# Will this change to a Trainium2 kernel pass its check?

The kernel runs 3 model parts in a row (switch, bloom560, glmedge) on the 8 cores of one Trainium2 chip. It is written with Tile and Bass and kept as a source tree under src/, which a build step joins into one file. The check builds it, runs it in the instruction-level simulator with the race detector on, and compares the outputs with a reference. The source before the change passes.

## The change

~~~diff
--- a/src/bloom560/attention.py
+++ b/src/bloom560/attention.py
@@ -33,16 +33,15 @@
         out = self.k.a.mix2[64 * (g % 2) : 64 * (g % 2) + 64, :, 64 * (g // 2) : 64 * (g // 2) + 64]
         return out.rearrange("p s (b j) -> p b s j", b=2), turned.rearrange("p (b s j) -> p b s j", b=2, s=8)
 def attention(k, loads):
-    one, two = Projection(k, 0, (0, 1, 2, 3)), Projection(k, 1, (3, 1, 1, 3))
+    one, two = Projection(k, 0, (0, 1, 5, 7)), Projection(k, 1, (3, 1, 1, 3))
     one.project(K)
     one.project(Q)
     one.project(V)
-    one.turn()
     def keys():
         two.project(K, one.ticks[K])
         k.pe.wait(k.nc.sync, k.pe.n)
         loads()
     Attention(k, (one, two)).run({
-        3: keys, 4: lambda: two.project(Q, one.ticks[TURNED]), 5: lambda: two.project(V, two.ticks[K]), 6: lambda: two.turn(two.ticks[Q]),
+        1: one.turn, 3: keys, 4: lambda: two.project(Q), 5: lambda: two.project(V, two.ticks[K]), 6: lambda: two.turn(two.ticks[Q]),
     })
 
--- a/src/switch/attention.py
+++ b/src/switch/attention.py
@@ -3,9 +3,9 @@
 class Attention(Units):
     units = [(0, i, 1024) for i in range(8)] + [(1, i, 1024) for i in range(4)]
     on_dve = (1, 3, 5, 7, 9)
-    def __init__(self, k, values):
+    def __init__(self, k):
         super().__init__(k)
-        a, self.values = k.a, values
+        a = k.a
         self.key, self.v = a.k1, a.v1
         self.s, self.p, self.pt, self.nat, self.negm, self.rec, self.back = a.s1, a.p1, a.pt1, a.nat1, a.negm1, a.rec1, a.flip
     def mix(self, u):
@@ -27,5 +27,6 @@
         counter.wait(k.nc.tensor, tick)
     for ticket in bias:
         k.nc.vector.wait_ge(*ticket)
-    Attention(k, values).run()
+    units = Attention(k)
+    units.run({0: lambda: setattr(units, "values", values())})
 
--- a/src/switch/sections.py
+++ b/src/switch/sections.py
@@ -48,11 +48,11 @@
         r0, terms = front.rstd(k, 0, last)
         k.pool.wait(nc.tensor, filled)
         warm(k, 3, 8)
+        keys = qkv.project(k, 1, 0, ready, folded)
         rb = front.rows(k, 0, terms)
         for i in (4, 5):
             front.square(k, got_x, i, last)
         k.pool.wait(nc.vector, zeros)
-        keys = qkv.project(k, 1, 0, ready, folded)
         k.act.wait(nc.tensor, rb)
         queries = qkv.project(k, 0, 0, ready, folded)
         k.act.wait(nc.vector, rb)
@@ -72,9 +72,9 @@
         qkv.scale(k, 1, 1, keys)
         qkv.scale(k, 0, 1, queries)
         queries = qkv.query_b(k)
-        v0 = qkv.project_v(k, 0, folded_v, r0, ones, ready[6])
-        v1 = qkv.project_v(k, 1, folded_v, r1, ones, ready[7])
-        attention.attention(k, [(k.dve, queries), (k.pool, late)], v1, got_b)
+        qkv.project_v(k, 0, folded_v, r0, ones, ready[6])
+        values = lambda: qkv.project_v(k, 1, folded_v, r1, ones, ready[7])
+        attention.attention(k, [(k.dve, queries), (k.pool, late)], values, got_b)
         nc.vector.wait_ge(*got_m)
         k.dve(nc.vector.tensor_copy(a.gm1f[:], a.gm1[:]))
         constants.build_rows(k, late)
~~~

## Review

The diff changes the number tuple given to the first Projection and the turn order in src/bloom560/attention.py, the late projection of values in src/switch/attention.py, and the order of keys and rows in src/switch/sections.py. Which files make up src/?

~~~text
$ wc -l src/*
    1 src/NAME
   47 src/bloom560/attention.py
    4 src/bloom560/config.py
   22 src/bloom560/front.py
   36 src/bloom560/load.py
   35 src/bloom560/mlp.py
   49 src/bloom560/outproj.py
   23 src/bloom560/plan.py
   57 src/bloom560/prepare.py
   34 src/bloom560/qkv.py
   66 src/bloom560/sections.py
  206 src/build.py
   40 src/common/arena.py
   16 src/common/columns.py
   44 src/common/constants.py
   48 src/common/exchange.py
   25 src/common/kernel.py
   16 src/common/norm.py
   32 src/common/order.py
   92 src/common/softmax.py
   21 src/common/stream.py
   14 src/common/warm.py
    3 src/glmedge/config.py
   32 src/glmedge/front.py
   13 src/glmedge/load.py
   67 src/glmedge/mlp.py
   16 src/glmedge/plan.py
   21 src/glmedge/sections.py
   29 src/main.py
   33 src/schedule.py
   30 src/switch/attention.py
   12 src/switch/combine.py
    6 src/switch/config.py
   69 src/switch/experts.py
   48 src/switch/fallback.py
   48 src/switch/front.py
   23 src/switch/load.py
   47 src/switch/outproj.py
   43 src/switch/plan.py
   56 src/switch/qkv.py
   68 src/switch/route.py
  120 src/switch/sections.py
 1712 total
~~~

The list shows the files of src/, with src/bloom560/attention.py at 47 lines. What do its lines say about Projection and its index tuple?

~~~text
$ cat -n src/bloom560/attention.py | sed -n '1,47p'
1	from src.bloom560.qkv import K, Q, TURNED, V, Projection
2	from src.common.softmax import WIDE, Units
3	class Attention(Units):
4	    units = [(h, i, 128 * i + 128) for c in range(2) for h in range(2) for i in range(4 * c, 4 * c + 4)]
5	    on_dve = (1, 3, 5, 7, 9, 11, 13)
6	    columns = WIDE
7	    def __init__(self, k, projections):
8	        super().__init__(k)
9	        a, self.projections = k.a, projections
10	        self.key, self.v = a.k2, a.v2
11	        self.s, self.p, self.pt, self.nat, self.negm, self.rec, self.back = a.s2, a.p2, a.pt2, a.nat2, a.negm2, a.rec2, a.ident
12	    def wait_for(self, c, *what):
13	        for m in what:
14	            for counter, tick in self.projections[c].ticks[m]:
15	                counter.wait(self.k.nc.tensor, tick)
16	    def score(self, u):
17	        if u % 8 == 0:
18	            self.wait_for(u // 8, Q, K)
19	        if u == 8:
20	            self.wait_for(1, V, TURNED)
21	        super().score(u)
22	    def mix(self, u):
23	        if u % 8 == 0:
24	            self.wait_for(u // 8, TURNED)
25	        super().mix(u)
26	    def q(self, head, tile):
27	        return (self.k.a.qb2 if head else self.k.a.qa2)[:, 128 * tile : 128 * tile + 128]
28	    def bias(self, head, tile, n):
29	        return self.k.a.alibi2[:, head, 1024 - n : 1024]
30	    def weights(self, p, j):
31	        return p[:, 128 * j : 128 * j + 128]
32	    def sent(self, g, turned):
33	        out = self.k.a.mix2[64 * (g % 2) : 64 * (g % 2) + 64, :, 64 * (g // 2) : 64 * (g // 2) + 64]
34	        return out.rearrange("p s (b j) -> p b s j", b=2), turned.rearrange("p (b s j) -> p b s j", b=2, s=8)
35	def attention(k, loads):
36	    one, two = Projection(k, 0, (0, 1, 2, 3)), Projection(k, 1, (3, 1, 1, 3))
37	    one.project(K)
38	    one.project(Q)
39	    one.project(V)
40	    one.turn()
41	    def keys():
42	        two.project(K, one.ticks[K])
43	        k.pe.wait(k.nc.sync, k.pe.n)
44	        loads()
45	    Attention(k, (one, two)).run({
46	        3: keys, 4: lambda: two.project(Q, one.ticks[TURNED]), 5: lambda: two.project(V, two.ticks[K]), 6: lambda: two.turn(two.ticks[Q]),
47	    })
~~~

The list shows src/common/softmax.py at 92 lines, a likely home of Units. What does each unit wait for?

~~~text
$ cat -n src/common/softmax.py | sed -n '1,80p'
1	from src.common.arena import BF
2	from src.common.kernel import ACTF, ALU, chain
3	NARROW = ((slice(0, 65), slice(0, 64), 64), (slice(65, 130), slice(0, 64), 64))
4	WIDE = ((slice(0, 128), slice(0, 64), 64), (slice(2, 130), slice(63, 127), 127))
5	class Units:
6	    key = v = s = p = pt = nat = negm = rec = back = None
7	    units = on_dve = ()
8	    columns = NARROW
9	    def __init__(self, k):
10	        self.k, self.t = k, {}
11	    def score(self, u):
12	        k, nc, (head, tile, n) = self.k, self.k.nc, self.units[u]
13	        if u >= 2:
14	            k.dve.wait(nc.tensor, self.t["max", u - 2])
15	        out = k.a.bank(2 * (u % 2), 2)
16	        for x in range(0, n, 512):
17	            last = nc.tensor.matmul(out[:, x : min(n, x + 512)], self.q(head, tile), self.key[:, x : min(n, x + 512)], start=True, stop=True)
18	        self.t["score", u] = k.pe(last)
19	    def maximum(self, u):
20	        k, v, (head, tile, n) = self.k, self.k.nc.vector, self.units[u]
21	        k.pe.wait(v, self.t["score", u])
22	        if u >= 2:
23	            k.act.wait(v, self.t["exp", u - 2])
24	        self.t["max", u] = k.dve(v.tensor_tensor_reduce(
25	            out=self.s[:, u % 2, 0:n], in0=k.a.bank(2 * (u % 2), 2)[:, 0:n], in1=self.bias(head, tile, n), scale=-1.0, scalar=3.0e38,
26	            op0=ALU.add, op1=ALU.min, accum_out=self.negm[:, u : u + 1],
27	        ))
28	    def exp(self, u):
29	        k, s, n = self.k, self.k.nc.scalar, self.units[u][2]
30	        k.dve.wait(s, self.t["max", u])
31	        if u >= 2:
32	            k.pe.wait(s, self.t["turn", u - 2])
33	        self.t["exp", u] = k.act(s.activation(self.p[:, u % 2, 0:n], self.s[:, u % 2, 0:n], ACTF.Exp, bias=self.negm[:, u : u + 1], scale=-1.0))
34	    def turn(self, u):
35	        k, nc, n = self.k, self.k.nc, self.units[u][2]
36	        k.act.wait(nc.tensor, self.t["exp", u])
37	        if u >= 2:
38	            counter, tick = self.t["copy", u - 2]
39	            counter.wait(nc.tensor, tick)
40	        for j in range(n // 128):
41	            last = nc.tensor.transpose(k.a.bank(4 + u % 2, dtype=BF)[:, 128 * j : 128 * j + 128], self.weights(self.p[:, u % 2, :], j), k.a.ident[:])
42	        self.t["turn", u] = k.pe(last)
43	    def copy(self, u):
44	        k, nc, n = self.k, self.k.nc, self.units[u][2]
45	        eng, c, copy = (nc.vector, k.dve, nc.vector.tensor_copy) if u in self.on_dve else (nc.scalar, k.act, nc.scalar.copy)
46	        k.pe.wait(eng, self.t["turn", u])
47	        if u >= 2:
48	            k.pe.wait(eng, self.t["mix", u - 2])
49	        self.t["copy", u] = c, c(copy(self.pt[:, u % 2, 0:n], k.a.bank(4 + u % 2, dtype=BF)[:, 0:n]))
50	    def mix(self, u):
51	        k, nc, (head, _, n) = self.k, self.k.nc, self.units[u]
52	        counter, tick = self.t["copy", u]
53	        counter.wait(nc.tensor, tick)
54	        if u % 4 == 0 and u >= 8:
55	            k.dve.wait(nc.tensor, self.t["sent", u // 4 - 2])
56	        taken = self.columns[head][0]
57	        out, v = k.a.bank(6 + u // 4 % 2)[:, 128 * (u % 4) :][:, 0 : taken.stop - taken.start], self.v[:].rearrange("p j h e -> p j (h e)")
58	        self.t["mix", u] = k.pe(chain(nc, out, ((self.pt[:, u % 2, 128 * j : 128 * j + 128], v[:, j, taken]) for j in range(n // 128))))
59	    def normalize(self, g):
60	        k, v, (_, own, total) = self.k, self.k.nc.vector, self.columns[self.units[4 * g][0]]
61	        out = k.a.bank(6 + g % 2).rearrange("p (u e) -> p u e", u=4)
62	        k.pe.wait(v, self.t["mix", 4 * g + 3])
63	        k.dve.wait(v, k.dve(v.reciprocal(self.rec[:, 0:4], out[:, :, total])))
64	        self.t["nat", g] = k.dve(v.tensor_tensor(self.nat[:], out[:, :, own], self.rec[:, 0:4].unsqueeze(2).broadcast_to([128, 4, 64]), op=ALU.mult))
65	    def send(self, g):
66	        k, nc = self.k, self.k.nc
67	        k.dve.wait(nc.tensor, self.t["nat", g])
68	        turned = k.a.bank(6 + g % 2, dtype=BF)[0:64, 0:512]
69	        for u in range(4):
70	            last = nc.tensor.transpose(turned[:, 128 * u : 128 * u + 128], self.nat[:, u, :], self.back[:])
71	        k.pe.wait(nc.vector, k.pe(last))
72	        out, in_ = self.sent(g, turned)
73	        self.t["sent", g] = k.dve(nc.vector.tensor_copy(out, in_))
74	    def run(self, beside=None):
75	        n = len(self.units)
76	        for step in range(n + 5):
77	            if step < n:
78	                self.score(step)
79	                self.maximum(step)
80	            if 1 <= step <= n:
~~~

Units uses banks 0 to 3 for scores, 4 and 5 for turns, 6 and 7 for mixes and sends. Lines up to 80 did not show where hooks run. Where within a step are they called?

~~~text
$ cat -n src/common/softmax.py | sed -n '74,92p'
74	    def run(self, beside=None):
75	        n = len(self.units)
76	        for step in range(n + 5):
77	            if step < n:
78	                self.score(step)
79	                self.maximum(step)
80	            if 1 <= step <= n:
81	                self.exp(step - 1)
82	            if 2 <= step <= n + 1:
83	                self.turn(step - 2)
84	                self.copy(step - 2)
85	            if 3 <= step <= n + 2:
86	                self.mix(step - 3)
87	            if step % 4 == 3 and step >= 7:
88	                self.normalize(step // 4 - 1)
89	            if step % 4 == 0 and step >= 8:
90	                self.send(step // 4 - 2)
91	            if step in (beside or {}):
92	                beside[step]()
~~~

The bloom560 attention takes Projection from src/bloom560/qkv.py. What do project and turn wait for there, and which banks does the index tuple select?

~~~text
$ cat -n src/bloom560/qkv.py | sed -n '1,34p'
1	from src.bloom560.config import KIN
2	from src.common.arena import BF
3	from src.common.kernel import ACTF, ALU, chain
4	Q, K, V, TURNED = range(4)
5	class Projection:
6	    def __init__(self, k, c, banks):
7	        self.k, self.c, self.banks, self.ticks = k, c, banks, {}
8	    def project(self, m, free=()):
9	        k, a, c, nc, v, s = self.k, self.k.a, self.c, self.k.nc, self.k.nc.vector, self.k.nc.scalar
10	        z = (a.zall2_1 if c else a.zall2_0)[:].rearrange("p r k (b j) -> p k b r j", b=2)
11	        for counter, tick in free:
12	            counter.wait(nc.tensor, tick)
13	        cols, bank, head_a, head_b = slice(512 * c, 512 * c + 512), a.bank(self.banks[m]), slice(0, 64), slice(64, 128)
14	        k.pe.wait(s, k.pe(chain(nc, bank.rearrange("p (b r j) -> p b r j", b=2, r=8), ((a.wqkv2[:, i, m, :], z[:, i, :, :, :]) for i in range(KIN)))))
15	        if m == V:
16	            self.ticks[V] = [(k.act, k.act(s.activation(a.vt2[:, cols], bank, ACTF.Identity, bias=a.bias2[:, 2:3])))]
17	            return
18	        k.pe.wait(v, k.pe.n)
19	        if m == K:
20	            self.ticks[K] = [(k.dve, k.dve(v.tensor_scalar(a.k2[:, cols], bank, a.bias2[:, 1:2], None, op0=ALU.add)))]
21	            return
22	        one = k.act(s.activation(a.qa2[head_a, cols], bank[head_a, :], ACTF.Identity, bias=a.bias2[head_a, 3:4], scale=0.125))
23	        two = k.dve(v.tensor_scalar(a.qb2[head_b, cols], bank[head_b, :], a.bias2[head_b, 0:1], 0.125, op0=ALU.add, op1=ALU.mult))
24	        self.ticks[Q] = [(k.act, one), (k.dve, two)]
25	    def turn(self, free=()):
26	        k, a, c, nc = self.k, self.k.a, self.c, self.k.nc
27	        for counter, tick in (*free, *self.ticks[V]):
28	            counter.wait(nc.tensor, tick)
29	        vt = a.bank(self.banks[TURNED], dtype=BF)[:, 0:512]
30	        for i in range(4):
31	            last = nc.tensor.transpose(vt[:, 128 * i : 128 * i + 128], a.vt2[:, 512 * c + 128 * i : 512 * c + 128 * i + 128], a.ident[:])
32	        k.pe.wait(nc.scalar, k.pe(last))
33	        out = a.v2[:, 4 * c : 4 * c + 4, :, 0:64]
34	        self.ticks[TURNED] = [(k.act, k.act(nc.scalar.copy(out, vt.rearrange("p (i h e) -> p i h e", i=4, h=2))))]
~~~

The diff moves the second project_v of the switch model into a hook at step 0. Which banks do the functions of src/switch/qkv.py use, and which counters do they wait on?

~~~text
$ cat -n src/switch/qkv.py | sed -n '1,56p'
1	import concourse.bass as bass
2	from src.common.kernel import ACTF, ALU, chain
3	from src.switch.config import KT
4	def natural(half):
5	    return half.rearrange("p (i t q) -> p t q i", i=4, q=32)
6	def tiles(half, back=False):
7	    x = half.rearrange("p (t u) -> p t u", t=4)
8	    return (x[:, :, ::-1] if back else x).rearrange("p t (q i) -> p t q i", i=4)
9	def load_w(k, names):
10	    a, ins = k.a, k.ins
11	    return {m: k.stream.load(a.w_raw, a.w_raw[:, m, :, :], ins[f"switch_w_{'qkv'[m]}"][:, :].rearrange("(p k) c -> p k c", p=128)) for m in names}
12	def fold_gain(k, got, gain, mats):
13	    nc, a, v, s = k.nc, k.a, k.nc.vector, k.nc.scalar
14	    for eng in (v, s):
15	        for m in mats:
16	            eng.wait_ge(*got[m])
17	        k.dve.wait(eng, gain)
18	    for t in range(KT):
19	        g = a.ga1f[:, t : t + 1]
20	        m = slice(mats[0], mats[-1] + 1)
21	        last_v = v.tensor_scalar_mul(a.w_qkv[:, t, m, 0:64], a.w_raw[:, m, t, bass.ds(k.half * 128, 64)], g)
22	        last_s = s.activation(a.w_qkv[:, t, m, 64:128], a.w_raw[:, m, t, 64:128], ACTF.Copy, scale=g)
23	    return k.dve(last_v), k.act(last_s)
24	def project(k, m, n, ready, folded):
25	    nc, a = k.nc, k.a
26	    for i in range(4 * n, 4 * n + 4):
27	        ready[i][0].wait(nc.tensor, ready[i][1])
28	    k.dve.wait(nc.tensor, folded[0])
29	    k.act.wait(nc.tensor, folded[1])
30	    return k.pe(chain(nc, a.bank(2 * m + n), ((a.w_qkv[:, t, m, :], a.h1t[:, t, 512 * n : 512 * n + 512]) for t in range(KT))))
31	def scale(k, m, n, projected):
32	    a, v, cols, bank = k.a, k.nc.vector, slice(512 * n, 512 * n + 512), k.a.bank(2 * m + n)
33	    k.pe.wait(v, projected)
34	    if m:
35	        return k.dve(v.tensor_tensor(tiles(a.k1[:, cols]), natural(bank), natural(a.rb1[:, cols]), op=ALU.mult))
36	    out = tiles(a.qa1[0:64, cols], back=True)
37	    return k.dve(v.scalar_tensor_tensor(out, natural(bank[0:64, :]), 0.125, natural(a.rb1[0:64, cols]), op0=ALU.mult, op1=ALU.mult))
38	def query_b(k):
39	    a, v = k.a, k.nc.vector
40	    q, rb = a.ps[64:128, bass.ds(k.half * 512, 512)], a.rb1[64:128, bass.ds(k.half * 512, 512)]
41	    return k.dve(v.scalar_tensor_tensor(tiles(a.qb1[64:128, :], back=True), natural(q), 0.125, natural(rb), op0=ALU.mult, op1=ALU.mult))
42	def project_v(k, n, folded, r1, ones, free):
43	    nc, a, pe, s = k.nc, k.a, k.pe, k.nc.scalar
44	    k.dve.wait(nc.tensor, folded[0])
45	    k.act.wait(nc.tensor, folded[1])
46	    free[0].wait(nc.tensor, free[1])
47	    out = a.bank(6 + n)
48	    for i in range(4):
49	        tok = slice(512 * n + 128 * i, 512 * n + 128 * i + 128)
50	        last = chain(nc, out[:, 128 * i : 128 * i + 128], ((a.h1t[:, t, tok], a.w_qkv[:, t, 2, :]) for t in range(KT)))
51	    pe.wait(s, pe(last))
52	    k.pool.wait(s, ones)
53	    k.act.wait(s, r1)
54	    for i in range(4):
55	        last = s.activation(a.v1[:, 4 * n + i, :, 0:64], out[:, 128 * i : 128 * i + 128].rearrange("p (h e) -> p h e", h=2), ACTF.Copy, scale=a.r1[:, 4 * n + i : 4 * n + i + 1])
56	    return k.act(last)
~~~

The diff moves keys ahead of rows in src/switch/sections.py. What stands before and after the moved call, and how are the ticks passed on?

~~~text
$ cat -n src/switch/sections.py | sed -n '1,80p'
1	from src.bloom560 import load as bloom_load
2	from src.bloom560 import prepare
3	from src.common import columns, constants
4	from src.common.norm import LN_EXP
5	from src.common.order import finished, section
6	from src.common.warm import touch, warm
7	from src.switch import attention, experts, front, load, outproj, qkv, route
8	def attend(k):
9	    nc, a = k.nc, k.a
10	    with section(
11	        k, "switch_attention",
12	        pe="ps ident zeros x1all h1t r1h r1l w_qkv qa1 qb1 k1 p1 pt1 v1 nat1 flip",
13	        act="ps x1all junk_s r1 rb1 h1t w_qkv w_raw ga1f v1 s1 negm1 p1 pt1",
14	        dve="ps ga1 gm1 ga1f gm1f x1all junk_v r1 rb1 h1t w_qkv w_raw k1 qa1 qb1 row16 same16 count counti bias_a bias_b s1 negm1 pt1 rec1 nat1 mix1",
15	        pool=constants.ALL + " gx2 bx2 wext2 r1 r1h r1l v1 mix1 qa1 qb1",
16	    ):
17	        nc.scalar.preload_act_table_set(LN_EXP)
18	        ident, filled, late = constants.build(k)
19	        ones = k.pool(nc.gpsimd.memset(a.v1[:, :, :, 64:65], 1.0))
20	        for tile in (a.qa1, a.qb1, a.mix1):
21	            zeros = k.pool(nc.gpsimd.memset(tile[:], 0.0))
22	        left_out = prepare.zero(k)
23	        got_x = front.load_x(k, 0)
24	        got_c = columns.direct(k, a.ga1, "switch_g_a", 6)
25	        got_w = qkv.load_w(k, (1, 0))
26	        got_x |= front.load_x(k, 1)
27	        got_w |= qkv.load_w(k, (2,))
28	        k.find_index()
29	        got_b = load.load_bias(k)
30	        load.load_out_projection(k)
31	        load.load_own_tokens(k)
32	        route.load_gates(k)
33	        got_m = columns.direct(k, a.gm1, "switch_g_m", 6)
34	        load.load_expert(k)
35	        bloom_load.load_qkv(k, left_out)
36	        bloom_load.load_vectors(k)
37	        columns.load_turned(k)
38	        bloom_load.load_out_projection(k)
39	        bloom_load.load_up(k, (0,))
40	        k.pool.wait(nc.tensor, ident)
41	        ready, last = {}, {}
42	        for i in range(4):
43	            front.turn(k, got_x, ready, i)
44	            front.square(k, got_x, i, last)
45	        nc.vector.wait_ge(*got_c)
46	        gain = k.dve(nc.vector.tensor_copy(a.ga1f[:], a.ga1[:]))
47	        folded = qkv.fold_gain(k, got_w, gain, (0, 1))
48	        r0, terms = front.rstd(k, 0, last)
49	        k.pool.wait(nc.tensor, filled)
50	        warm(k, 3, 8)
51	        rb = front.rows(k, 0, terms)
52	        for i in (4, 5):
53	            front.square(k, got_x, i, last)
54	        k.pool.wait(nc.vector, zeros)
55	        keys = qkv.project(k, 1, 0, ready, folded)
56	        k.act.wait(nc.tensor, rb)
57	        queries = qkv.project(k, 0, 0, ready, folded)
58	        k.act.wait(nc.vector, rb)
59	        qkv.scale(k, 1, 0, keys)
60	        qkv.scale(k, 0, 0, queries)
61	        for i in range(4, 8):
62	            front.turn(k, got_x, ready, i)
63	        for i in (6, 7):
64	            front.square(k, got_x, i, last)
65	        r1, terms = front.rstd(k, 1, last)
66	        keys = qkv.project(k, 1, 1, ready, folded)
67	        rb = front.rows(k, 1, terms)
68	        folded_v = qkv.fold_gain(k, got_w, gain, (2,))
69	        k.act.wait(nc.tensor, rb)
70	        queries = qkv.project(k, 0, 1, ready, folded)
71	        k.act.wait(nc.vector, rb)
72	        qkv.scale(k, 1, 1, keys)
73	        qkv.scale(k, 0, 1, queries)
74	        queries = qkv.query_b(k)
75	        v0 = qkv.project_v(k, 0, folded_v, r0, ones, ready[6])
76	        v1 = qkv.project_v(k, 1, folded_v, r1, ones, ready[7])
77	        attention.attention(k, [(k.dve, queries), (k.pool, late)], v1, got_b)
78	        nc.vector.wait_ge(*got_m)
79	        k.dve(nc.vector.tensor_copy(a.gm1f[:], a.gm1[:]))
80	        constants.build_rows(k, late)
~~~

The diff removes values from the constructor of the switch Attention class. Where does src/switch/attention.py read values, and what does attention wait for before the units run?

~~~text
$ cat -n src/switch/attention.py | sed -n '1,30p'
1	import concourse.bass as bass
2	from src.common.softmax import Units
3	class Attention(Units):
4	    units = [(0, i, 1024) for i in range(8)] + [(1, i, 1024) for i in range(4)]
5	    on_dve = (1, 3, 5, 7, 9)
6	    def __init__(self, k, values):
7	        super().__init__(k)
8	        a, self.values = k.a, values
9	        self.key, self.v = a.k1, a.v1
10	        self.s, self.p, self.pt, self.nat, self.negm, self.rec, self.back = a.s1, a.p1, a.pt1, a.nat1, a.negm1, a.rec1, a.flip
11	    def mix(self, u):
12	        self.k.act.wait(self.k.nc.tensor, self.values)
13	        super().mix(u)
14	    def q(self, head, tile):
15	        return (self.k.a.qb1 if head else self.k.a.qa1)[:, 128 * tile : 128 * tile + 128]
16	    def bias(self, head, tile, n):
17	        table, at = (self.k.a.bias_b, 128 * (3 - tile)) if head else (self.k.a.bias_a, 128 * (7 - tile))
18	        return table[:, at : at + n]
19	    def weights(self, p, j):
20	        return p[:, 512 * (j // 4) + j % 4 : 512 * (j // 4) + 512 : 4]
21	    def sent(self, g, turned):
22	        mix = self.k.a.mix1
23	        out = mix[0:64, :, 64 * g : 64 * g + 64] if g < 2 else mix[64:128, :, bass.ds(self.k.half * 64, 64)]
24	        return out.rearrange("p s (b j) -> p b s j", b=2), turned.rearrange("p (b s j) -> p b s j", b=2, s=8)
25	def attention(k, ready, values, bias):
26	    for counter, tick in ready:
27	        counter.wait(k.nc.tensor, tick)
28	    for ticket in bias:
29	        k.nc.vector.wait_ge(*ticket)
30	    Attention(k, values).run()
~~~

The moved keys call now stands ahead of front.rows, a function of the switch model's front code. Which banks do rstd, rows and square in src/switch/front.py write, and which engines read them?

~~~text
$ cat -n src/switch/front.py | sed -n '1,48p'
1	from src.common.arena import BF
2	from src.common.kernel import ACTF, ALU
3	from src.common.norm import mean_square
4	from src.switch.config import D, EPS, KT
5	ON_ACT = (1, 3, 4, 5, 7)
6	def load_x(k, half):
7	    x, got = k.ins["switch_x"][512 * half : 512 * half + 512, :].rearrange("(p i) f -> p i f", i=4), {}
8	    for i in (0, 2):
9	        ticket = k.stream.load(k.a.x1all, k.a.x1all[:, 4 * half + i : 4 * half + i + 2, :], x[:, i : i + 2, :])
10	        got |= {4 * half + i: ticket, 4 * half + i + 1: ticket}
11	    return got
12	def turn(k, got, ready, i):
13	    nc, a, pe = k.nc, k.a, k.pe
14	    nc.tensor.wait_ge(*got[i])
15	    if i >= 4:
16	        ready[i - 4][0].wait(nc.tensor, ready[i - 4][1])
17	    turned = a.bank(4 + i % 4, dtype=BF)[:, 0:D]
18	    for t in range(KT):
19	        last = nc.tensor.transpose(turned[:, 128 * t : 128 * t + 128], a.x1all[:, i, t::KT], a.ident[:])
20	    tick = pe(last)
21	    eng, c, copy = (nc.scalar, k.act, nc.scalar.copy) if i in ON_ACT else (nc.vector, k.dve, nc.vector.tensor_copy)
22	    pe.wait(eng, tick)
23	    ready[i] = c, c(copy(a.h1t[:, :, 128 * i : 128 * i + 128], turned.rearrange("p (k t) -> p k t", k=KT)))
24	def square(k, got, i, last):
25	    nc, a = k.nc, k.a
26	    eng, c, junk = (nc.scalar, k.act, a.junk_s) if i % 2 else (nc.vector, k.dve, a.junk_v)
27	    eng.wait_ge(*got[i])
28	    c.wait(eng, last.get(c, 0))
29	    last[c] = c(mean_square(nc, eng, junk[:], a.x1all[:, i, :], D, a.r1[:, i : i + 1]))
30	def rstd(k, half, last):
31	    nc, a, s, g, act, pool = k.nc, k.a, k.nc.scalar, k.nc.gpsimd, k.act, k.pool
32	    cols = slice(4 * half, 4 * half + 4)
33	    k.dve.wait(s, last[k.dve])
34	    act.wait(s, last[act])
35	    act.wait(s, act(s.activation(a.r1[:, cols], a.r1[:, cols], ACTF.Ln, bias=EPS)))
36	    r1 = act(s.activation(a.r1[:, cols], a.r1[:, cols], ACTF.Exp, scale=-0.5))
37	    act.wait(g, r1)
38	    pool.wait(g, pool(g.tensor_copy(a.r1h[:, cols], a.r1[:, cols])))
39	    return r1, pool(g.tensor_tensor(a.r1l[:, cols], a.r1[:, cols], a.r1h[:, cols], op=ALU.subtract))
40	def rows(k, half, terms):
41	    nc, a = k.nc, k.a
42	    k.pool.wait(nc.tensor, terms)
43	    for i in range(4):
44	        for term in (a.r1h, a.r1l):
45	            row = term[:, 4 * half + i : 4 * half + i + 1].broadcast_to([128, 128])
46	            last = nc.tensor.matmul(a.bank(half)[:, 128 * i : 128 * i + 128], row, a.ident[:], start=term is a.r1h, stop=term is a.r1l)
47	    k.pe.wait(nc.scalar, k.pe(last))
48	    return k.act(nc.scalar.copy(a.rb1[:, 512 * half : 512 * half + 512], a.bank(half)))
~~~

A bank may hold work of the section before bloom560 attention. What precedes attention in src/bloom560/sections.py, and what follows it?

~~~text
$ cat -n src/bloom560/sections.py | sed -n '1,66p'
1	from src.bloom560 import attention, front, load, mlp, outproj, prepare
2	from src.common.kernel import ACTF
3	from src.common.norm import LN_EXP
4	from src.common.order import finished, section
5	from src.common.warm import touch, warm
6	from src.glmedge import front as glm_front
7	from src.glmedge import load as glm_load
8	from src.glmedge import mlp as glm_mlp
9	from src.switch import combine
10	def begin(k):
11	    with section(
12	        k, "bloom_norm",
13	        pe="ps comb back_in ident z2 zeros",
14	        act="ps zeros y0b mv2 z2t",
15	        dve="y0b st2 mv2 z2 qa2 qb2 v2",
16	    ):
17	        touch(k, pe="comb", act="z2t", dve="y0b z2")
18	        k.act.wait(k.nc.scalar, k.act(k.nc.scalar.activation(k.a.y0b[:, 767:768], k.a.zeros[:, 0:1], ACTF.Copy)))
19	        front.norm(k, *combine.combine(k))
20	        finished(k, k.dve, "z2t", "ps")
21	        prepare.pad(k)
22	def attend(k):
23	    with section(
24	        k, "bloom_attention",
25	        pe="ps ident wqkv2 zall2_0 zall2_1 vt2 qa2 qb2 k2 p2 pt2 v2 nat2 zeros",
26	        act="ps zeros bias2 qa2 vt2 v2 s2 negm2 p2 pt2",
27	        dve="ps bias2 qb2 k2 alibi2 negm2 s2 pt2 rec2 nat2 mix2",
28	        pool="strip3",
29	    ):
30	        glm_front.constants(k)
31	        def loads():
32	            load.load_up(k, (2, 7))
33	            load.load_row_biases(k)
34	            load.load_down(k, range(4))
35	        touch(k, pe="wqkv2", act="qa2 vt2 v2 p2", dve="k2 qb2 s2 mix2")
36	        warm(k, 3, 16)
37	        attention.attention(k, loads)
38	def feed(k):
39	    nc = k.nc
40	    with section(
41	        k, "bloom_mlp",
42	        pe="ps zeros ones brow2 ident y0b got2 wo2 z3 h3t hid2 y1b " + " ".join(f"wd2_{i}" for i in range(8)),
43	        act="ps zeros mv2 shift2 z3 h3t gm2f bm2f hid2 cols r3",
44	        dve="g3 g3f w3u",
45	    ):
46	        gain = glm_load.load_gain(k)
47	        touch(k, pe="wo2 wu2_0 wu2_1 wu2_3 wu2_4 wu2_5 wu2_6 wd2_0 wd2_1", act="hid2", dve="z3 h3t")
48	        warm(k, 2, 12)
49	        ticks = outproj.project(k)
50	        k.pe.wait(nc.sync, ticks[0])
51	        late = load.load_down(k, range(4, 8))
52	        k.pe.wait(nc.sync, ticks[1])
53	        loaded = glm_load.load_gate_up(k) | {"g": gain}
54	        ready = outproj.norm(k, ticks)
55	        glm_front.own_rows(k)
56	        finished(k, k.dve, "own3")
57	        gelu = mlp.up(k, ready)
58	        finished(k, k.pe, *(f"wu2_{i}" for i in range(8)))
59	        k.pe.wait(nc.sync, k.pe.n)
60	        glm_load.load_down(k)
61	        nc.scalar.preload_act_table_set(LN_EXP)
62	        glm_mlp.fold(k, loaded, "gate", range(8))
63	        done = mlp.down(k, gelu, late)
64	        glm_front.scale(k, *glm_front.round_rows(k, done))
65	        finished(k, k.dve, *"ps st2 mv2 shift2 z3 h3t gm2f bm2f junk3 r3 strip3 w3g z4".split())
66	        glm_mlp.fold(k, loaded, "up", range(8))
~~~

In Units.run hooks follow score and maximum of their step. Hazards: (a) maximum(0) writing s1 and negm1 while the later project_v(1) still reads h1t and w_qkv; (b) bloom560 banks 5, 7 and 3; (c) bank 2 and the reordered rows. Where does src/switch/plan.py place these tiles?

~~~text
$ cat -n src/switch/plan.py | sed -n '1,43p'
1	from src.common.arena import A0, BF, F32, I32, WD2, WU2, stack
2	from src.switch.config import SLOTS
3	E0 = WD2
4	N0 = WU2 + 37_376
5	PLAN = {
6	    **stack(E0, ("w_e_gate", [6, 1536], BF), ("w_e_up", [6, 1536], BF), ("w_e_down", [12, 768], BF), end=WU2),
7	    **stack(N0, ("w_raw", [3, 6, 192], BF), ("w_qkv", [6, 3, 128], BF), ("wo1", [8, 768], BF), end=WU2 + 65_536),
8	    **stack(WU2 + 28_672, ("xo", [768], BF)),
9	    **stack(WU2 + 30_720, ("bias_a", [1920], BF), ("bias_b", [1408], BF), end=N0),
10	    **stack(A0, ("x1all", [8, 768], BF), ("h1t", [6, 1024], BF)),
11	    **stack(WU2 + 24_576, ("rb1", [1024], F32)),
12	    **stack(A0, ("s1", [2, 1024], F32), ("p1", [2, 1024], BF), ("pt1", [2, 1024], BF), ("nat1", [4, 64], BF)),
13	    **stack(A0 + 24_576, ("qa1", [1024], BF), ("k1", [1024], BF), ("v1", [8, 2, 65], BF), ("qb1", [512], BF), ("mix1", [8, 128], BF), ("got1", [8, 128], BF)),
14	    **stack(
15	        A0 + 35_872,
16	        ("sel", [2, 128], BF), ("comb", [2, 128], BF), ("compact", [2, 256], BF), ("expand", [2, 2, 128], BF),
17	        ("sent_in", [2, 768], BF), ("back_in", [2, 768], BF),
18	    ),
19	    **stack(WU2 + 21_504, ("junk_v", [768], BF), ("junk_s", [768], BF)),
20	    **stack(
21	        A0,
22	        ("h1", [768], BF), ("sent", [2, 768], BF), ("hc", [6, SLOTS], BF), ("hid1", [12, 192], BF), ("eo", [2, 768], BF),
23	        ("back", [2, 768], BF), ("relu1", [2, SLOTS], F32), end=A0 + 22_016,
24	    ),
25	    **stack(
26	        A0 + 48_160,
27	        ("r1", [8], F32), ("r1h", [8], BF), ("r1l", [8], BF), ("negm1", [12], F32), ("rec1", [4], F32), ("rr", [8], F32), ("rhl", [2], BF), end=A0 + 48_640,
28	    ),
29	}
30	FALLBACK = stack(
31	    A0 + 18_912,
32	    ("fh", [768], BF), ("ft", [6, 128], BF), ("facc", [768], F32), ("fw", [2, 6, 128], BF), ("fd", [768], BF), ("frelu", [128], F32),
33	    ("fhid", [128], BF), ("fgate", [1], F32), ("fterm", [2, 768], BF), end=A0 + 35_872,
34	)
35	ROUTE = stack(
36	    WU2 + 61_184,
37	    ("count", [256], F32),
38	    ("pos16", [2, 16], F32),
39	    ("row16", [2], F32),
40	    ("counti", [256], I32),
41	    ("gown", [8], BF), ("gownf", [8], F32), ("gall", [8, 8], BF), ("mown", [8], BF), ("mall", [8, 8], BF), ("mine", [8], BF), ("mexp", [8, 16], BF),
42	    ("rank", [8], F32), ("val", [2, 2], F32), ("nrow", [2], F32), ("nrowb", [2], BF), ("cnt", [64], F32), ("selg", [2, 128], BF), ("ncmax", [12], F32), ("flag", [2], I32), end=WU2 + 65_536,
43	)
~~~

In src/switch/plan.py s1 and p1 lie over x1all, and pt1 and nat1 over h1t. For (b), bloom560 maximum and exp now precede one.turn. Do s2, p2 or negm2 overlap vt2, v2 or zall2?

~~~text
$ cat -n src/bloom560/plan.py | sed -n '1,23p'
1	from src.common.arena import A0, BF, F32, W0, WD2, WO2, WQ2, WU2, stack
2	PLAN = {
3	    **{f"wd2_{c}": (WD2 + 8192 * c, [4, 1024], BF) for c in range(8)},
4	    **{f"wu2_{c}": (WU2 + 8192 * c, [4096], BF) for c in range(8)},
5	    **stack(WO2, ("wo2", [8, 1024], BF)),
6	    **stack(WQ2, ("wraw2", [3, 6, 128], BF), ("wqkv2", [6, 3, 128], BF), end=A0),
7	    **stack(WU2 + 16_384, ("wext2", [3, 6, 128], BF), end=WU2 + 21_504),
8	    **stack(W0 + 40_960, ("s2", [2, 1024], F32), ("p2", [2, 1024], BF), ("pt2", [2, 1024], BF), end=W0 + 57_344),
9	    **stack(W0 + 57_344, ("alibi2", [2, 1024], F32), end=WU2),
10	    **stack(
11	        A0,
12	        ("y0b", [768], BF), ("z2", [768], BF), ("z2t", [2, 6, 64], BF), ("qa2", [1024], BF), ("qb2", [1024], BF), ("k2", [1024], BF),
13	        ("vt2", [1024], BF), ("v2", [8, 2, 65], BF), ("nat2", [4, 64], BF), end=A0 + 22_016,
14	    ),
15	    **stack(A0 + 22_016, ("zall2_0", [8, 6, 64], BF), ("zall2_1", [8, 6, 64], BF), ("mix2", [8, 128], BF), ("got2", [8, 128], BF)),
16	    **stack(A0 + 22_016, ("hid2", [32, 128], BF), ("h3t", [8, 128], BF), ("z3", [1024], BF)),
17	    **stack(A0 + 38_944, ("y1b", [1024], BF), ("brow2", [2, 1024], BF), end=A0 + 45_088),
18	    **stack(
19	        A0 + 47_136,
20	        ("slope2", [2], BF), ("ga2", [6], BF), ("ba2", [6], BF), ("gx2", [6], BF), ("bx2", [6], BF), ("ga2f", [6], F32), ("gx2f", [6], F32),
21	        ("gm2", [8], BF), ("bm2", [8], BF), ("gm2f", [8], F32), ("bm2f", [8], F32), ("negm2", [16], F32), ("rec2", [8], F32), ("bias2", [4], F32), ("st2", [4, 6], F32), ("mv2", [2], F32), ("shift2", [1], F32), end=A0 + 48_160,
22	    ),
23	}
~~~

In src/bloom560/plan.py s2, p2 and pt2 together fill W0 + 40960 to W0 + 57344, apart from vt2 and v2 above A0. The bloom_norm section runs before bloom_attention; what the latter waits for at entry was not shown, so it stays open. What does the check give on the changed kernel?

## Verdict

1. The change moves the first Projection's V and turned to banks 5 and 7 and one.turn to step 1, switch project_v(1) behind maximum(0), and project K ahead of rows.
2. Switch SBUF: maximum(0) now need not wait for project_v(1). plan.py lines 10 and 12 put s1 and p1 over x1all; pt1 and nat1 over h1t. project_v reads h1t, w_qkv and r1. copy(0) writes pt1 after waiting for turn(0) (softmax.py line 46), a later tensor tick. This heaviest risk is closed.
3. Bank 7: project_v waits ready[7]; mix(0) waits the scalar tick set at step 0, ahead of mix(4). An instance attribute carries it.
4. K uses bank 2, rows bank 0, warm bank 3; project still waits ready and folded, and Q still waits rb. Closed.
5. Bloom560: one.turn waits V's scalar tick, so turn(1) may take bank 5. mix(0) waits TURNED before mix(4) takes bank 7. For n up to 512 scores use banks 0 and 2, so bank 3 held warm's output alone and Q needs no wait. s2 and p2 lie apart from vt2 and v2 (plan.py lines 8 to 15).
6. Waits name earlier emitted ticks, so no cycle appears. The hook keys waits for mix(0), hence TURNED.
7. Open: entry waits of the bloom560 attention section for banks 5 and 7. Low weight; passes.

Forecast: passes.

## The check

~~~text
tile_stack_switch_bloom560_glmedge.py: 40 modules, 1547 lines
Relative error of output 0 in the simulator: 4.050e-03
Relative error of output 1 in the simulator: 6.743e-03
Relative error of output 2 in the simulator: 7.995e-03
1 passed
~~~

## What the pass rests on

The run passed, with relative errors below 0.01 printed. Safety likely rests on project_v(1) standing ahead of turn(0) on the tensor engine, since copy(0) writes pt1 over h1t behind turn(0). Which docs lines say what the race detector compares?

~~~text
$ grep -rnE 'RaceCondition|race detector|[Rr]ace detect' docs
(library or docs, not printed)
~~~

Which lines of the libraries hold the messages potentially conflicting and RaceCondition?

~~~text
$ grep -rnE 'potentially conflicting|RaceCondition|race_detect' lib/concourse
(library or docs, not printed)
~~~

The docs lines cover PSUM conflicts between two engines that reach the same bank and the same quadrant of partitions without an order. The h1t order could surface as a bad read or as a race, so the V bank is tested instead. Does V back in bank 2 make score(1) race with the scalar read?

Bank 5 for V in src/bloom560/attention.py keeps the scalar activation of project(V) away from score(1). Score(0) waits for Q and K alone, score(1) waits for nothing, and the wait for V's tick now sits in one.turn, emitted after score(1). With V back in bank 2, score(1) writes columns 0 to 255 of that bank while the scalar engine may still read all 512 columns into vt2. The tensor engine's write is then unordered with that read, so the race detector should report the pair.

~~~diff
--- a/src/bloom560/attention.py
+++ b/src/bloom560/attention.py
@@ -33,7 +33,7 @@
         out = self.k.a.mix2[64 * (g % 2) : 64 * (g % 2) + 64, :, 64 * (g // 2) : 64 * (g // 2) + 64]
         return out.rearrange("p s (b j) -> p b s j", b=2), turned.rearrange("p (b s j) -> p b s j", b=2, s=8)
 def attention(k, loads):
-    one, two = Projection(k, 0, (0, 1, 5, 7)), Projection(k, 1, (3, 1, 1, 3))
+    one, two = Projection(k, 0, (0, 1, 2, 7)), Projection(k, 1, (3, 1, 1, 3))
     one.project(K)
     one.project(Q)
     one.project(V)
~~~

The run should give a data race, RaceCondition or its subclass PsumBankConflict, between the tensor engine's score(1) matmul on bank 2 and the scalar activation of project(V) that reads bank 2.

~~~text
tile_stack_switch_bloom560_glmedge.py: 40 modules, 1547 lines
E   concourse.bass_interp.WorkerRaceCondition: Worker process crashed during simulation: 1 (exit code 1), 2 (exit code 1), 3 (exit code 1), 4 (exit code 1), 5 (exit code 1), 6 (exit code 1), 7 (exit code 1), 8 (exit code 1)
E   Worker 1 raised bass_rust.PsumBankConflict: PSUM bank conflict (core 0): Activation READ(ps) and the earlier PE WRITE(ps) both use PSUM bank 2, partitions 0-31, and nothing orders them: the earlier instruction is PE instruction #716 and engine Activation is only synchronized with PE instructions through #714. Two engines may not access one 2048-byte PSUM bank within the same 32-partition quadrant at the same time, reads included and whether or not their bytes overlap (here partitions 0-127 on PE and 0-127 on Activation): the bank is one single-ported RAM per partition and the hardware does not arbitrate. On trn2 the NEFF runs to completion and NRT reports TRAINIUM_NC_ERROR_TYPE_PSUM_COLLISION (NRT_EXEC_COMPLETED_WITH_ERR, code 1004), a colliding read can return corrupted data and a colliding Activation or DVE write is mostly dropped; measured for every pairing of a PE write, an Activation read or write and a DVE read or write in one block, clean across quadrants and across banks. Order the two with a semaphore wait, or put them on different banks. (neuron-cc's scheduler fences su
E   Prior Instruction I-2090 :  PE Matmult out=[dt.float32@ps_set+1024:[[4096, 128], [1, 256]]] in=[dt.bfloat16@timed_kernel/k2_208_set:[[1024, 128], [1, 256]], dt.bfloat16@timed_kernel/qa2_206_set+128:[[1024, 128], [1, 128]]] start_tensor_calc=True stop_tensor_calc=True tile_size=(128, 128) tile_position=(0, 0)  update:S[pe]++1 layer=timed_kernel
E   Current Instruction I-2084 : ACT Activation wait:S[pe]>=95 out=[dt.bfloat16@timed_kernel/vt2_209_set:[[1024, 128], [1, 512]]] in=[dt.float32@ps_set+1024:[[4096, 128], [1, 512]], dt.float32@timed_kernel/bias2_234_set+2:[[4, 128], [1, 1]], 1, 0] func=ActivationFunctionType.Identity  update:S[act]++1 layer=timed_kernel
E   Prior WRITE AP: PhysicalAccessPattern(ap=[[4096, 128], [1, 256]], offset=1024, dtype=dt.float32, dynamic_ap_info=None, memref='ps', memsetref='ps_set', shape_register=None, bass_ap=None)
E   Current READ AP: PhysicalAccessPattern(ap=[[4096, 128], [1, 512]], offset=1024, dtype=dt.float32, dynamic_ap_info=None, memref='ps', memsetref='ps_set', shape_register=None, bass_ap=None)
E   Prior Instruction Traceback:
E     File "test_sim_stack_switch_bloom560_glmedge.py", line 1161, in test_tile_stack_switch_bloom560_glmedge
E       _rtest()
E     File "test_sim_stack_switch_bloom560_glmedge.py", line 867, in test_tile_stack_switch_bloom560_glmedge
E       _ret = tile_stack_switch_bloom560_glmedge_kernel(tc, ins, outs)
E     File "src/main.py:29, in tile_stack_switch_bloom560_glmedge_kernel
E       schedule__run(k)
E     File "src/schedule.py:21, in schedule__run
E       bloom560_sections__attend(k)
E     File "src/bloom560/sections.py:37, in bloom560_sections__attend
E       bloom560_attention__attention(k, loads)
E     File "src/bloom560/attention.py:44, in bloom560_attention__attention
E       bloom560_attention__Attention(k, (one, two)).run({
E     File "src/common/softmax.py:78, in run
E       self.score(step)
E     File "src/bloom560/attention.py:21, in score
E       super().score(u)
E     File "src/common/softmax.py:17, in score
E       last = nc.tensor.matmul(out[:, x : min(n, x + 512)], self.q(head, tile), self.key[:, x : min(n, x + 512)], start=True, stop=True)
E   Current Instruction Traceback:
E     File "test_sim_stack_switch_bloom560_glmedge.py", line 1161, in test_tile_stack_switch_bloom560_glmedge
E       _rtest()
E     File "test_sim_stack_switch_bloom560_glmedge.py", line 867, in test_tile_stack_switch_bloom560_glmedge
E       _ret = tile_stack_switch_bloom560_glmedge_kernel(tc, ins, outs)
E     File "src/main.py:29, in tile_stack_switch_bloom560_glmedge_kernel
E       schedule__run(k)
E     File "src/schedule.py:21, in schedule__run
E       bloom560_sections__attend(k)
E     File "src/bloom560/sections.py:37, in bloom560_sections__attend
E       bloom560_attention__attention(k, loads)
E     File "src/bloom560/attention.py:39, in bloom560_attention__attention
E       one.project(bloom560_qkv__V)
E     File "src/bloom560/qkv.py:16, in project
E       self.ticks[bloom560_qkv__V] = [(k.act, k.act(s.activation(a.vt2[:, cols], bank, common_kernel__ACTF.Identity, bias=a.bias2[:, 2:3])))]
E   (The other workers' errors are in this exception's `raised`, and on stderr.)
1 failed
~~~

## Why

In src/bloom560/attention.py the change emits one.turn, which holds the tensor engine's wait for V's tick on the act semaphore, after score(1), and moves one's V from PSUM bank 2 to bank 5. Score(1) writes bank 2 without that wait; bank 5 is written next by turn(1), behind it. With V put back in bank 2, the run raised PsumBankConflict between score(1)'s matmul and the scalar activation from bank 2 into vt2. The runs do not isolate the other edits, such as bank 7 for TURNED or, in src/switch/sections.py, the earlier keys and the later project_v(1).

In both versions that passed, the tensor engine next wrote the bank of one's V behind a wait for V's scalar tick; in the one that failed, score(1) wrote it ahead of that wait.

Read before the verdict: src/bloom560/attention.py:1-47, src/common/softmax.py:1-80, src/common/softmax.py:74-92, src/bloom560/qkv.py:1-34, src/switch/qkv.py:1-56, src/switch/sections.py:1-80, src/switch/attention.py:1-30, src/switch/front.py:1-48, src/bloom560/sections.py:1-66, src/switch/plan.py:1-43, src/bloom560/plan.py:1-23.
